# Will this change to a Trainium2 kernel pass its check?

The kernel runs 3 model parts in a row (sdxl, openelm, qwen317) on the 8 cores of one Trainium2 chip. It is written with Tile and Bass and kept as a source tree under src/, which a build step joins into one file. The check builds it, runs it in the instruction-level simulator with the race detector on, and compares the outputs with a reference. The source before the change passes.

## The change

~~~diff
--- a/src/common/consts.py
+++ b/src/common/consts.py
@@ -1,23 +1,27 @@
 from src.common.arena import F32, BF16
 from src.common.kernel import Alu
-VECTORS = {}
-ROWS = 0
-for _name, _n in (("sdxl_g_a", 10), ("sdxl_b_a", 10), ("sdxl_g_c", 10), ("sdxl_b_c", 10), ("sdxl_g_m", 10), ("sdxl_b_m", 10),
-                  ("sdxl_b_gate", 5), ("sdxl_b_up", 5), ("openelm_g_a", 12), ("openelm_g_m", 12), ("qwen317_g_m", 16)):
-    VECTORS[_name] = (ROWS, _n)
-    ROWS += _n
+GROUPS = ((("sdxl_g_a", 10), ("sdxl_b_a", 10)),
+          (("sdxl_g_c", 10), ("sdxl_b_c", 10), ("sdxl_g_m", 10), ("sdxl_b_m", 10), ("sdxl_b_gate", 5), ("sdxl_b_up", 5),
+           ("openelm_g_a", 12), ("openelm_g_m", 12), ("qwen317_g_m", 16)))
+VECTORS, ROWS = {}, [0, 0]
+for _g, _names in enumerate(GROUPS):
+    for _name, _n in _names:
+        VECTORS[_name] = (_g, ROWS[_g], _n)
+        ROWS[_g] += _n
 REGIONS = [
     ("ident", 130048, [128, 128], BF16, "setup", "end"),
     ("pair2", 130560, [128, 128], F32, "setup", "end"),
     ("pair4", 131072, [128, 128], F32, "setup", "end"),
-    ("vecs", 131584, [128, 128], F32, "s_self", "end"),
-    ("vstage", 132096, [128, 128], BF16, "setup", "s_self"),
+    ("vecs0", 131584, [128, 20], F32, "s_self", "s_self"),
+    ("vecs1", 131680, [128, 90], F32, "s_rows", "end"),
+    ("vstage0", 132096, [128, 128], BF16, "setup", "s_self"),
+    ("vstage1", 206720, [128, 128], BF16, "setup", "s_rows"),
     ("epsc", 211904, [128, 2], F32, "setup", "end"),
     ("identf", 211968, [128, 128], F32, "setup", "end"),
 ]
 def make(k):
     t, pool = k.t, k.pool
-    identf, pair2, pair4 = t["identf"], t["pair2"], t["pair4"]
+    identf = t["identf"]
     k.eps = {}
     for i, e in enumerate((1e-5, 1e-6)):
         k.eps[e] = t["epsc"][:, i:i + 1]
@@ -38,23 +42,25 @@
     pool.tensor_copy(t["permE"][:, :].rearrange("p (q m t) -> p q m t", q=4, m=2), identf[:, :].rearrange("p (m q t) -> p q m t", m=2, q=4))
     pool.memset(t["permQ"][:, :], 0.0)
     pool.tensor_copy(t["permQ"][:, :].rearrange("p (q m t) -> p q m t", q=4, m=2)[:, :, 0], identf[:, 0:64].rearrange("p (q t) -> p q t", q=4))
-def small_loads(k):
-    out = []
-    for name, (row, n) in VECTORS.items():
+def small_loads(k, group):
+    out, stage = [], k.t[f"vstage{group}"]
+    for name, (g, row, n) in VECTORS.items():
+        if g != group:
+            continue
         src = k.ins[name].rearrange("(k p) -> k p", p=128)
         if name.startswith("openelm"):
             src = k.ins[name].rearrange("(q j p) -> j q p", p=128, j=3)
-        out.append((k.t["vstage"], k.t["vstage"][row:row + n, :], src))
+        out.append((stage, stage[row:row + n, :], src))
     return out
-def turn_vectors(s):
-    t, n = s.k.t, ROWS
-    ps = s.k.pair[3][:, 1, :].bitcast(BF16)
-    m = s.pe.did(s.pe.eng.transpose(ps[:, 0:n], t["vstage"][0:n, :], t["ident"][0:n, 0:n]))
+def turn_vectors(s, group, bank):
+    t, n = s.k.t, ROWS[group]
+    ps = bank.bitcast(BF16)
+    m = s.pe.did(s.pe.eng.transpose(ps[:, 0:n], t[f"vstage{group}"][0:n, :], t["ident"][0:n, 0:n]))
     def copy():
         s.dve.wait(s.pe, m)
-        return s.dve.did(s.dve.eng.tensor_copy(t["vecs"][:, 0:n], ps[:, 0:n]))
+        return s.dve.did(s.dve.eng.tensor_copy(t[f"vecs{group}"][:, 0:n], ps[:, 0:n]))
     return copy
 def vec(k, name, i=0, n=1):
-    row, _ = VECTORS[name]
-    return k.t["vecs"][:, row + i:row + i + n]
+    group, row, _ = VECTORS[name]
+    return k.t[f"vecs{group}"][:, row + i:row + i + n]
 
--- a/src/common/setup.py
+++ b/src/common/setup.py
@@ -1,21 +1,23 @@
 import concourse.bass as bass
 from src.common import consts
-def small_loads(k):
+def own_rows(k):
     t, ins, pid = k.t, k.ins, k.pid
-    out = consts.small_loads(k)
-    own = lambda ap, pattern, **n: ap.rearrange(pattern, **n)[bass.ds(pid, 1)]
+    out = []
     for c in range(2):
         for h in range(2):
             p0 = 64 * c + 32 * h
             out.append((t["xr"], t["xr"][p0:p0 + 32, :], ins["sdxl_x"][bass.ds(pid * 32 + 256 * h, 32), 640 * c:640 * c + 640]))
-        for i, n in enumerate(("sdxl_b_o", "sdxl_b_co", "sdxl_b_down")):
+    for i, n in enumerate(("sdxl_b_o", "sdxl_b_co", "sdxl_b_down")):
+        for c in range(2):
             out.append((t["bias3"], t["bias3"][64 * c:64 * c + 64, i, :], ins[n][640 * c:640 * c + 640].unsqueeze(0).broadcast_to([64, 640])))
     return out
+def burst(k, name, eng, loads):
+    sem = k.tc.alloc_semaphore(name)
+    tensors = {id(t): t for t, _, _ in loads}
+    with k.tc.tile_critical(name=name, done={(sem, 16 * len(loads)): [t[:] for t in tensors.values()]}):
+        for _, part, source in loads:
+            eng.dma_start(out=part, in_=source).then_inc(sem, 16)
 def load(k, more):
-    loads = small_loads(k) + more
-    sem = k.tc.alloc_semaphore("small")
-    tensors = {id(t): t for t, _, _ in loads}
-    with k.tc.tile_critical(name="small", done={(sem, 16 * len(loads)): [t[:] for t in tensors.values()]}):
-        for _, part, source in loads:
-            k.act.dma_start(out=part, in_=source).then_inc(sem, 16)
+    burst(k, "small_act", k.act, consts.small_loads(k, 0))
+    burst(k, "small_pool", k.pool, own_rows(k) + consts.small_loads(k, 1) + more)
 
--- a/src/common/stream.py
+++ b/src/common/stream.py
@@ -5,11 +5,11 @@
     def __init__(self, k, loads):
         self.k, self.loads, self.i = k, loads, 0
         self.sems = [k.tc.alloc_semaphore(f"stream{i}") for i in range(RING)]
-    def go(self, *steps, hold=None):
+    def go(self, *steps, hold=()):
         k, done, counts = self.k, {}, [0] * RING
         with k.tc.tile_critical(name="stream_" + steps[0], done=done):
-            if hold is not None:
-                k.sp.keepalive_nop([k.sp.lower_ap(k.t[hold][:])])
+            for name in hold:
+                k.sp.keepalive_nop([k.sp.lower_ap(k.t[name][:])])
             for step in steps:
                 for tensor, part, source in self.loads[step]:
                     r = self.i % RING
@@ -19,6 +19,5 @@
                     counts[r] += 16
                     done.setdefault((self.sems[r], counts[r]), []).append(tensor[:])
                     self.i += 1
-            if hold is not None:
-                done[self.sems[r], counts[r]].append(k.t[hold][:])
+            done[self.sems[r], counts[r]].extend(k.t[name][:] for name in hold)
 
--- a/src/main.py
+++ b/src/main.py
@@ -5,7 +5,6 @@
 from src.openelm import attn as e_attn, ffn as e_ffn, hand_over, loads as e_loads, plan as e_plan, qkv as e_qkv, tables
 from src.qwen317 import ffn as q_ffn, intake as q_intake, loads as q_loads, plan as q_plan
 from src.sdxl import attn, cross_kv, ffn, intake, ln1, loads as s_loads, plan as s_plan, rows
-from src.common.exchange import all_gather
 STEPS = ["setup", "s_self", "s_ckv", "s_mix", "s_rows", "s_ag", "s_ffn", "s_rs", "e_in", "e_kv", "e_attn", "e_ag", "e_ffn", "e_rs",
          "q_in", "q_ag", "q_ffn", "q_rs", "q_sum", "end"]
 ALL8, FOUR = ("core_a", "core_b", "hbm"), ("core_a", "core_b")
@@ -26,29 +25,33 @@
     setup.load(k, tables.small_loads(k))
     consts.make(k)
     k.pool.memset(t["mixS"][:], 0.0)
+    intake.run(k)
+    consts.make_more(k)
+    tables.make(k)
     with section(k, "self") as s:
         attn.run(s, ln1.run(s))
     attn.exchange(k)
-    intake.run(k)
-    consts.make_more(k)
-    tables.make(k)
     cross_kv.run(k)
     cross_kv.exchange(k)
-    stream.go("wcq", "wco", "up", hold="mixR")
+    stream.go("wcq", "wco", "gate", hold=["mixR", "ckR", "cvR"])
     rows.run(k)
-    all_gather(k, [(t["h3R"][:], t["h3S"][:].rearrange("p k n -> p (k n)"))])
-    stream.go("down", "e_qkv", "e_wo", hold="h3R")
+    ffn.gather(k)
+    stream.go("up", "down", "e_qkv", "e_wo", hold=["h3R"])
     ffn.run(k)
     ffn.exchange(k)
     hand_over.run(k)
     e_qkv.exchange(k)
     hand_over.copy_out(k)
-    stream.go("e_up", "e_down", hold="kvR")
+    stream.go("e_up", "e_down", hold=["kvR", "y0R"])
     e_attn.run(k)
+    e_ffn.gather(k)
+    stream.go("q_up", "q_down", hold=["e_hR"])
     e_ffn.run(k)
-    stream.go("q_up", "q_down", hold="e_rsR")
+    e_ffn.exchange(k)
     q_intake.run(k)
+    q_ffn.gather(k)
     q_ffn.run(k)
+    q_ffn.exchange(k)
     q_intake.copy_out(k)
     q_ffn.finish(k)
 
--- a/src/openelm/attn.py
+++ b/src/openelm/attn.py
@@ -60,5 +60,5 @@
         s.ready(s.dve, d, t["e_hS"])
         s.finished(s.pe, *(t[x] for x in ("e_qT", "kvR", "ident", "identf", "pair4", "e_mask", "e_v", "e_P", "e_PT", "e_mT", "e_wo", "resid", "e_xn", "ste")), *k.pair)
         s.finished(s.act, *(t[x] for x in ("e_P", "e_PT", "e_mT", "e_xn", "ste", "epsc")), *k.pair)
-        s.finished(s.dve, *(t[x] for x in ("e_v", "e_P", "e_xn", "ste", "vecs", "resid")), *k.pair)
+        s.finished(s.dve, *(t[x] for x in ("e_v", "e_P", "e_xn", "ste", "vecs1", "resid")), *k.pair)
 
--- a/src/openelm/ffn.py
+++ b/src/openelm/ffn.py
@@ -41,7 +41,6 @@
         s.ready(dve, dve.n, src)
 def run(k):
     t = k.t
-    all_gather(k, [(t["e_hR"][:], t["e_hS"][:].rearrange("p k n -> p (k n)"))])
     with section(k, "openelm_ffn") as s:
         s.act.eng.preload_act_table(Act.Silu)
         banks = Banks(s)
@@ -49,6 +48,11 @@
         s.finished(s.pe, t["e_hR"], t["e_wg"], t["e_wu"], t["e_wdn"], t["e_hid"])
         s.finished(s.act, t["e_sil"], *k.pair)
         s.finished(s.dve, t["e_sil"], t["e_hid"], *k.pair)
+def gather(k):
+    t = k.t
+    all_gather(k, [(t["e_hR"][:], t["e_hS"][:].rearrange("p k n -> p (k n)"))])
+def exchange(k):
+    t = k.t
     scatter_sums(k, t["e_rsR"], [t["e_rsS0"], t["e_rsS1"]], 4)
 def finish(s):
     t, pe, dve = s.k.t, s.pe, s.dve
--- a/src/openelm/hand_over.py
+++ b/src/openelm/hand_over.py
@@ -15,7 +15,7 @@
         qkv.turn(s, qkv.rotate(s, n))
         s.finished(s.pe, *(t[x] for x in ("rsR", "identf", "ident", "permS", "pair4", "resid", "y0", "e_hT", "e_wqkv", "e_rot", "e_xn", "ste")), *k.pair)
         s.finished(s.act, *(t[x] for x in ("e_xn", "ste", "epsc", "e_q5")), *k.pair)
-        s.finished(s.dve, *(t[x] for x in ("e_xn", "ste", "vecs", "e_hT", "resid", "e_q5", "e_rot", "e_sq", "e_tmp", "e_tab", "e_qT")), *k.pair)
+        s.finished(s.dve, *(t[x] for x in ("e_xn", "ste", "vecs1", "e_hT", "resid", "e_q5", "e_rot", "e_sq", "e_tmp", "e_tab", "e_qT")), *k.pair)
         s.finished(s.pool, *(t[x] for x in ("e_q5", "e_tmp", "e_tab")))
 def copy_out(k):
     t = k.t
--- a/src/qwen317/ffn.py
+++ b/src/qwen317/ffn.py
@@ -51,15 +51,19 @@
         lane, out = (dve, act)[n % 2], t[f"q_rsS{n}"]
         lane.wait(pe, c)
         s.ready(lane, lane.did(lane.eng.tensor_copy(out[:], ps) if lane is dve else lane.eng.copy(out[:], ps)), out)
+def gather(k):
+    t = k.t
+    all_gather(k, [(t["q_hR"][:], t["q_hS"][:].rearrange("p a n -> p (a n)"))])
 def run(k):
     t = k.t
-    all_gather(k, [(t["q_hR"][:], t["q_hS"][:].rearrange("p a n -> p (a n)"))])
     with section(k, "qwen_ffn") as s:
         s.act.eng.preload_act_table(Act.Silu)
         down(s, up(s, gains(s)))
         s.finished(s.pe, t["q_hT"], t["q_wg"], t["q_wu"], t["q_hn"], t["q_hid"], t["q_wdn"], t["ident"])
-        s.finished(s.act, t["q_hR"], t["q_hT"], t["vecs"], t["q_sil"], *k.pair)
-        s.finished(s.dve, t["q_hR"], t["q_hT"], t["vecs"], t["q_sil"], t["q_hn"], t["q_hid"], *k.pair)
+        s.finished(s.act, t["q_hR"], t["q_hT"], t["vecs1"], t["q_sil"], *k.pair)
+        s.finished(s.dve, t["q_hR"], t["q_hT"], t["vecs1"], t["q_sil"], t["q_hn"], t["q_hid"], *k.pair)
+def exchange(k):
+    t = k.t
     rows = lambda n: t["q_rsR"][16 * n:16 * n + 16]
     send(k, [(rows(n), t[f"q_rsS{n}"][:], "rearrange", "R (S t) f -> S t R f", {}) for n in range(4)], [t["q_rsR"][:]])
 def finish(k):
--- a/src/sdxl/attn.py
+++ b/src/sdxl/attn.py
@@ -93,8 +93,8 @@
     heads.turn(9)
     heads.mix(4)
     s.finished(s.pe, *(t[n] for n in ("s_wq", "s_wk", "s_wv", "hT", "qT", "kT", "v", "PT", "ident")), k.pair[1], k.pair[2], k.pair[3])
-    s.finished(s.act, *(t[n] for n in ("qT", "v", "P", "PT", "mixS", "hT", "junk", "st1", "st2", "vecs", "epsc", "x1", "x3")), *k.pair)
-    s.finished(s.dve, *(t[n] for n in ("kT", "v", "P", "PT", "hT", "st1", "st2", "vecs", "x0", "x1", "x2", "x3", "xn0", "xn1", "xn2", "xn3")), *k.pair)
+    s.finished(s.act, *(t[n] for n in ("qT", "v", "P", "PT", "mixS", "hT", "junk", "st1", "st2", "vecs0", "epsc", "x1", "x3")), *k.pair)
+    s.finished(s.dve, *(t[n] for n in ("kT", "v", "P", "PT", "hT", "st1", "st2", "vecs0", "x0", "x1", "x2", "x3", "xn0", "xn1", "xn2", "xn3")), *k.pair)
 def exchange(k):
     t = k.t
     send(k, [(t["mixR"][:].rearrange("p s (r u) -> p s r u", r=8), t["mixS"][:], "rearrange", "R p S s u -> S p s R u", {})], [t["mixR"][:]])
--- a/src/sdxl/ffn.py
+++ b/src/sdxl/ffn.py
@@ -1,29 +1,35 @@
 from src.common.banks import Banks
 from src.common.consts import vec
-from src.common.exchange import scatter_sums
+from src.common.exchange import all_gather, scatter_sums
 from src.common.kernel import Act, Alu
 from src.common.order import section
 def up(s, banks):
     t, pe, act, dve = s.k.t, s.pe, s.act, s.dve
     h3 = t["h3R"][:].rearrange("p r (k m t) -> p k m r t", k=10, m=4)
-    done = []
-    for i in range(5):
-        counts, taken = [], [banks.take(), banks.take()]
-        for (_, ps), w in zip(taken, (t["s_wg"], t["s_wu"])):
-            for kk in range(10):
-                inst = pe.eng.matmul(ps, w[:, kk, 128 * i:128 * i + 128], h3[:, kk], start=kk == 0, stop=kk == 9)
-            counts.append(pe.did(inst))
-        (gq, gp), (uq, up_) = taken
-        gel = t["gel"][:, i % 2, :]
-        act.wait(pe, counts[0])
+    gates, ups, done = {}, {}, []
+    def product(out, w, i):
+        q, ps = banks.take()
+        for kk in range(10):
+            inst = pe.eng.matmul(ps, w[:, kk, 128 * i:128 * i + 128], h3[:, kk], start=kk == 0, stop=kk == 9)
+        out[i] = q, ps, pe.did(inst)
+    def hidden(i):
+        (gq, gp, g), (uq, up_, u), gel = gates[i], ups[i], t["gel"][:, i % 2, :]
+        act.wait(pe, g)
         if i > 1:
             act.wait(dve, done[i - 2])
         a = act.did(act.eng.activation(gel, gp, Act.Gelu_apprx_tanh, bias=vec(s.k, "sdxl_b_gate", i)))
         banks.read(gq, act, a)
-        dve.wait(pe, counts[1])
+        dve.wait(pe, u)
         dve.wait(act, a)
         done.append(dve.did(dve.eng.scalar_tensor_tensor(out=t["hid"][:, i, :], in0=up_, scalar=vec(s.k, "sdxl_b_up", i), in1=gel, op0=Alu.add, op1=Alu.mult)))
         banks.read(uq, dve, done[i])
+    for i in range(3):
+        product(gates, t["s_wg"], i)
+    for i in range(5):
+        product(ups, t["s_wu"], i)
+        hidden(i)
+        if i + 3 < 5:
+            product(gates, t["s_wg"], i + 3)
     return done
 def down(s, banks, hid):
     t, pe, act, dve = s.k.t, s.pe, s.act, s.dve
@@ -50,8 +56,11 @@
         hid = up(s, banks)
         down(s, banks, hid)
         s.finished(s.pe, t["h3R"], t["s_wg"], t["s_wu"], t["s_wdn"], t["hid"])
-        s.finished(s.act, t["gel"], t["vecs"], *k.pair)
-        s.finished(s.dve, t["gel"], t["hid"], t["vecs"], *k.pair)
+        s.finished(s.act, t["gel"], t["vecs1"], *k.pair)
+        s.finished(s.dve, t["gel"], t["hid"], t["vecs1"], *k.pair)
+def gather(k):
+    t = k.t
+    all_gather(k, [(t["h3R"][:], t["h3S"][:].rearrange("p k n -> p (k n)"))])
 def exchange(k):
     scatter_sums(k, k.t["rsR"], [k.t[f"rsS{m}"] for m in range(4)], 2)
 def finish(s):
--- a/src/sdxl/ln1.py
+++ b/src/sdxl/ln1.py
@@ -51,7 +51,7 @@
 def run(s):
     n, normed = {}, {}
     s.act.eng.preload_act_table_set("natural_log_exp_and_others")
-    copy = turn_vectors(s)
+    copy = turn_vectors(s, 0, s.k.pair[3][:, 1, :])
     n[0] = stats_dve(s, 0)
     n[1] = stats_act(s, 1)
     n[2] = stats_dve(s, 2)
@@ -63,6 +63,6 @@
     normed[2] = normalize(s, 2, n[2])
     normed[3] = normalize(s, 3, n[3])
     second = turn(s, 1, normed)
-    s.finished(s.pe, *(s.k.t[f"xn{j}"] for j in range(4)), s.k.t["ident"], s.k.t["vstage"])
+    s.finished(s.pe, *(s.k.t[f"xn{j}"] for j in range(4)), s.k.t["ident"], s.k.t["vstage0"])
     return first, second
 
--- a/src/sdxl/loads.py
+++ b/src/sdxl/loads.py
@@ -16,7 +16,9 @@
     for n in ("cq", "co"):
         w = tiles(ins["sdxl_w_" + n])
         out["w" + n] = [(t["s_w" + n], t["s_w" + n][:, 5 * i:5 * i + 5, :], w[:, 5 * i:5 * i + 5, :]) for i in range(2)]
-    out["up"] = [(t["s_wg"], t["s_wg"][:], tiles(ins["sdxl_w_gate"])), (t["s_wu"], t["s_wu"][:], tiles(ins["sdxl_w_up"]))]
+    for n in ("gate", "up"):
+        dst, w = t["s_w" + n[0]], tiles(ins["sdxl_w_" + n])
+        out[n] = [(dst, dst[:, 5 * i:5 * i + 5, :], w[:, 5 * i:5 * i + 5, :]) for i in range(2)]
     out["down"] = [(t["s_wdn"], t["s_wdn"][:], tiles(ins["sdxl_w_down"]))]
     return out
 
--- a/src/sdxl/plan.py
+++ b/src/sdxl/plan.py
@@ -35,7 +35,7 @@
     ("xr", 204800, [128, 640], BF16, "setup", "s_ckv"),
     ("mem", 111360, [128, 2048], BF16, "setup", "s_ckv"),
     ("memT", 115456, [128, 16, 128], BF16, "s_ckv", "s_ckv"),
-    ("ckvS", 206080, [128, 320], BF16, "s_ckv", "s_ckv"),
+    ("ckvS", 146432, [128, 320], BF16, "s_ckv", "s_ckv"),
     ("ckT", 147456, [128, 10, 128], BF16, "s_rows", "s_rows"),
     ("c_xn", 150016, [128, 640], BF16, "s_rows", "s_rows"),
     ("h2T", 151296, [128, 10, 64], BF16, "s_rows", "s_rows"),
--- a/src/sdxl/rows.py
+++ b/src/sdxl/rows.py
@@ -1,3 +1,4 @@
+from src.common.consts import turn_vectors
 from src.common.fold import halves, layer_norm, project, turn
 from src.common.kernel import Alu
 from src.common.order import section
@@ -11,7 +12,9 @@
         parts = lambda i: 64 if i % 3 == 2 else 128
         n = project(s, k.pair[0], lambda i: t["mixR"][0:parts(i), i % 3, 64 * (i // 3):64 * (i // 3) + 64],
                     lambda i: t["s_wo"][0:parts(i), i, :], range(12), resid=t["resid"])
+        copy = turn_vectors(s, 1, k.pair[3][:, 1, :])
         n = layer_norm(s, k.pair[0], n, t["c_xn"], t["stl"], k.pair[1][:, 0, :])
+        copy()
         kept = keep(s, k.pair[0], 1)
         n = turn(s, t["c_xn"], n, t["h2T"], k.pair[1][:, 1, :], "sdxl_g_c", "sdxl_b_c")
         keys = cross_kv.turn_keys(s, k.pair[3])
@@ -24,7 +27,7 @@
         n = turn(s, t["f_xn"], n, t["h3S"], k.pair[1][:, 1, :], "sdxl_g_m", "sdxl_b_m")
         s.ready(s.dve, n, t["h3S"])
         s.finished(s.pe, *(t[x] for x in ("mixR", "s_wo", "resid", "identf", "ident", "pair2", "h2T", "s_wcq", "s_wco", "ckR", "cq", "cqT", "ckT",
-                                          "cvR", "cP", "cPT", "cmT", "c_xn", "f_xn", "stl")), *k.pair)
+                                          "cvR", "cP", "cPT", "cmT", "c_xn", "f_xn", "stl", "vstage1")), *k.pair)
         s.finished(s.act, *(t[x] for x in ("cq", "stl", "epsc", "stc", "cP", "cPT", "cmT")))
-        s.finished(s.dve, *(t[x] for x in ("resid", "bias3", "vecs", "h2T", "cq", "cqT", "ckT", "stc", "stl", "cP", "cPT", "cmT", "c_xn", "f_xn")), *k.pair)
+        s.finished(s.dve, *(t[x] for x in ("resid", "bias3", "vecs1", "h2T", "cq", "cqT", "ckT", "stc", "stl", "cP", "cPT", "cmT", "c_xn", "f_xn")), *k.pair)
 
~~~

## Review

The diff adds turn_vectors(s, 1, k.pair[3][:, 1, :]) and copy() to src/sdxl/rows.py between project and turn_keys, so a PSUM bank and the DVE order are in question. What else in rows.py uses k.pair[3], and in which order is work issued around the hunk?

~~~text
$ cat -n src/sdxl/rows.py | sed -n '1,32p'
1	from src.common.fold import halves, layer_norm, project, turn
2	from src.common.kernel import Alu
3	from src.common.order import section
4	from src.sdxl import cross, cross_kv
5	def keep(s, pair, i):
6	    t, dve = s.k.t, s.dve
7	    return dve.did(dve.eng.tensor_tensor(out=halves(t["resid"][:]), in0=pair[:, :, 0:320], in1=halves(t["bias3"][:, i, :]), op=Alu.add))
8	def run(k):
9	    t = k.t
10	    with section(k, "rows") as s:
11	        parts = lambda i: 64 if i % 3 == 2 else 128
12	        n = project(s, k.pair[0], lambda i: t["mixR"][0:parts(i), i % 3, 64 * (i // 3):64 * (i // 3) + 64],
13	                    lambda i: t["s_wo"][0:parts(i), i, :], range(12), resid=t["resid"])
14	        n = layer_norm(s, k.pair[0], n, t["c_xn"], t["stl"], k.pair[1][:, 0, :])
15	        kept = keep(s, k.pair[0], 1)
16	        n = turn(s, t["c_xn"], n, t["h2T"], k.pair[1][:, 1, :], "sdxl_g_c", "sdxl_b_c")
17	        keys = cross_kv.turn_keys(s, k.pair[3])
18	        q = cross.queries(s, n, keys)
19	        cross.attend(s, q, keys)
20	        s.pe.wait(s.dve, kept)
21	        n = project(s, k.pair[0], lambda i: t["cmT"][:, i, :], lambda i: t["s_wco"][:, i, :], range(10), resid=t["resid"])
22	        n = layer_norm(s, k.pair[0], n, t["f_xn"], t["stl"], k.pair[1][:, 0, :])
23	        kept = keep(s, k.pair[0], 2)
24	        n = turn(s, t["f_xn"], n, t["h3S"], k.pair[1][:, 1, :], "sdxl_g_m", "sdxl_b_m")
25	        s.ready(s.dve, n, t["h3S"])
26	        s.finished(s.pe, *(t[x] for x in ("mixR", "s_wo", "resid", "identf", "ident", "pair2", "h2T", "s_wcq", "s_wco", "ckR", "cq", "cqT", "ckT",
27	                                          "cvR", "cP", "cPT", "cmT", "c_xn", "f_xn", "stl")), *k.pair)
28	        s.finished(s.act, *(t[x] for x in ("cq", "stl", "epsc", "stc", "cP", "cPT", "cmT")))
29	        s.finished(s.dve, *(t[x] for x in ("resid", "bias3", "vecs", "h2T", "cq", "cqT", "ckT", "stc", "stl", "cP", "cPT", "cmT", "c_xn", "f_xn")), *k.pair)
~~~

In rows.py line 17 passes k.pair[3] to cross_kv.turn_keys, and lines 16 and 24 pass vector names to turn, imported from src/common/fold.py. Which engine reads vec there, what does it wait on, and which engine works in layer_norm, between which and turn the new copy() lands?

~~~text
$ cat -n src/common/fold.py | sed -n '1,60p'
1	from src.common.arena import BF16
2	from src.common.consts import vec
3	from src.common.kernel import Act, Alu
4	EPS_LN, EPS_RMS = 1e-5, 1e-6
5	def halves(ap):
6	    return ap.rearrange("p (a n) -> p a n", a=2)
7	def project(s, pair, lhs, w, steps, resid=None):
8	    pe, t = s.pe, s.k.t
9	    if resid is not None:
10	        for b in range(2):
11	            pe.eng.matmul(pair[:, b, 0:320], t["identf"][:, :], resid[:, 320 * b:320 * b + 320], start=True, stop=False)
12	    for i in steps:
13	        for b in range(2):
14	            for c in range(2):
15	                col = 640 * c + 320 * b
16	                inst = pe.eng.matmul(pair[64 * c:64 * c + 64, b, 0:320], lhs(i), w(i)[:, col:col + 320],
17	                                     start=resid is None and i == steps[0], stop=i == steps[-1])
18	    return pe.did(inst)
19	def layer_norm(s, pair, n, xn, st, small):
20	    k, pe, act, dve = s.k, s.pe, s.act, s.dve
21	    bn, mom, tot = st[:, 0:12].rearrange("p (a b) -> p a b", b=6), st[:, 12:14], st[:, 14:18]
22	    dve.wait(pe, n)
23	    for b in range(2):
24	        m = dve.did(dve.eng.bn_stats(out=bn[:, b, :], in_=pair[:, b, 0:320]))
25	    dve.wait(dve, m)
26	    dve.wait(dve, dve.did(dve.eng.bn_aggr(out=mom, in_=bn)))
27	    m = dve.did(dve.eng.scalar_tensor_tensor(out=mom[:, 1:2], in0=mom[:, 0:1], scalar=mom[:, 0:1], in1=mom[:, 1:2], op0=Alu.mult, op1=Alu.add))
28	    pe.wait(dve, m)
29	    m = pe.did(pe.eng.matmul(small[:, 0:2], k.t["pair2"][:, :], mom, start=True, stop=True))
30	    dve.wait(pe, m)
31	    dve.wait(dve, dve.did(dve.eng.tensor_copy(tot[:, 0:2], small[:, 0:2])))
32	    m = dve.did(dve.eng.scalar_tensor_tensor(out=tot[:, 2:3], in0=tot[:, 0:1], scalar=tot[:, 0:1], in1=tot[:, 1:2], op0=Alu.mult, op1=Alu.subtract))
33	    act.wait(dve, m)
34	    r = tot[:, 3:4]
35	    act.wait(act, act.did(act.eng.activation(r, tot[:, 2:3], Act.Ln, scale=-1.0, bias=k.eps[EPS_LN])))
36	    m = act.did(act.eng.activation(r, r, Act.Exp, scale=-0.5))
37	    dve.wait(act, m)
38	    return dve.did(dve.eng.tensor_scalar(out=halves(xn[:]), in0=pair[:, :, 0:320], scalar1=tot[:, 0:1], scalar2=r, op0=Alu.subtract, op1=Alu.mult))
39	def turn(s, xn, n, out, bank, gain, bias):
40	    k, pe, act, dve = s.k, s.pe, s.act, s.dve
41	    ps = bank.bitcast(BF16)[:, 0:640].rearrange("p (j n) -> p j n", j=5)
42	    pe.wait(dve, n)
43	    for j in range(5):
44	        inst = pe.eng.transpose(ps[:, j, :], xn[:, 128 * j:128 * j + 128], k.t["ident"][:, :])
45	    m = pe.did(inst)
46	    dve.wait(pe, m)
47	    for c in range(2):
48	        for j in range(5):
49	            m = dve.did(dve.eng.tensor_scalar(out=out[:, 5 * c + j, :], in0=ps[:, j, 64 * c:64 * c + 64], scalar1=vec(k, gain, 5 * c + j),
50	                                              scalar2=vec(k, bias, 5 * c + j), op0=Alu.mult, op1=Alu.add))
51	    return m
~~~

In fold.py line 49 DVE reads vec; line 42 makes PE wait for n, the count of line 38, taken before copy(), and line 46 waits for PE only. So DVE's vecs1 write-to-read order and PE's reuse of k.pair[3] after copy() are open. Which lines of cross_kv.py write that pair, and where do turn_keys' waits stand?

~~~text
$ grep -rnE '^' src/sdxl/cross_kv.py
1:from src.common.arena import BF16
2:from src.common.exchange import all_gather
3:from src.common.order import section
4:def run(k):
5:    t = k.t
6:    with section(k, "cross_kv") as s:
7:        pe, act, dve = s.pe, s.act, s.dve
8:        put = []
9:        for half in range(2):
10:            ps = k.pair[3][:, half, :].bitcast(BF16).rearrange("p (k n) -> p k n", k=8)
11:            for i in range(8):
12:                kk = 8 * half + i
13:                inst = pe.eng.transpose(ps[:, i, :], t["mem"][:, 128 * kk:128 * kk + 128], t["ident"][:, :])
14:            n = pe.did(inst)
15:            lane, out = (act, dve)[half], t["memT"][:, 8 * half:8 * half + 8, :]
16:            lane.wait(pe, n)
17:            put.append((lane, lane.did(lane.eng.tensor_copy(out, ps) if half else lane.eng.copy(out, ps))))
18:        ps = k.pair[2][:, 0, 0:320].rearrange("p (a n) -> p a n", a=2)
19:        for kk in range(16):
20:            pe.wait(*put[kk // 8])
21:            inst = pe.eng.matmul(ps, t["memT"][:, kk, :], t["s_wckv"][:, :, kk, :], start=kk == 0, stop=kk == 15)
22:        n = pe.did(inst)
23:        act.wait(pe, n)
24:        act.did(act.eng.copy(t["ckvS"][:, :], k.pair[2][:, 0, 0:320]))
25:        s.finished(pe, t["mem"], t["memT"], t["s_wckv"], t["ident"])
26:        s.finished(act, t["memT"], t["ckvS"], k.pair[3], k.pair[2])
27:        s.finished(dve, t["memT"], k.pair[3])
28:def exchange(k):
29:    t = k.t
30:    all_gather(k, [(t["ckR"][:], t["ckvS"][:, 0:160]), (t["cvR"][:], t["ckvS"][:, 160:320])])
31:def turn_keys(s, pair):
32:    t, pe, dve = s.k.t, s.pe, s.dve
33:    ck = t["ckR"][:].rearrange("p r f -> p (r f)")
34:    for part, n in ((0, 8), (1, 2)):
35:        ps = pair[:, part, :].bitcast(BF16).rearrange("p (k n) -> p k n", k=8)
36:        for i in range(n):
37:            b = 8 * part + i
38:            inst = pe.eng.transpose(ps[:, i, :], ck[:, 128 * b:128 * b + 128], t["ident"][:, :])
39:        dve.wait(pe, pe.did(inst))
40:        m = dve.did(dve.eng.tensor_copy(t["ckT"][:, 8 * part:8 * part + n, :], ps[:, 0:n, :]))
(41 lines in all)
~~~

In cross_kv.py lines 34-38 turn_keys transposes into pair[:, 1, :] for part 1 with no PE wait, the bank where turn_vectors puts the 90 new columns that copy() reads on DVE. The file src/common/order.py, source of section, holds wait and did: does pe.wait(dve, n) reach just count n?

~~~text
$ cat -n src/common/order.py | sed -n '1,60p'
1	from contextlib import contextmanager
2	class Lane:
3	    def __init__(self, name, eng, sem):
4	        self.name, self.eng, self.sem = name, eng, sem
5	        self.start()
6	    def start(self):
7	        self.n, self.seen = 0, {}
8	    def did(self, inst):
9	        inst.then_inc(self.sem, 1)
10	        self.n += 1
11	        return self.n
12	    def wait(self, lane, n=None):
13	        n = lane.n if n is None else n
14	        if self.seen.get(lane.name, 0) < n:
15	            self.eng.wait_ge(lane.sem, n)
16	            self.seen[lane.name] = n
17	class Section:
18	    def __init__(self, k, done):
19	        self.k, self.done, self.last = k, done, []
20	        self.pe, self.act, self.dve, self.pool = (k.lanes[n] for n in ("pe", "act", "dve", "pool"))
21	        for lane in k.lanes.values():
22	            lane.start()
23	    def ready(self, lane, n, *tensors):
24	        self.done.setdefault((lane.sem, n), []).extend(t[:] for t in tensors)
25	    def finished(self, lane, *tensors):
26	        self.last.append((lane, tensors))
27	    def close(self):
28	        for lane, tensors in self.last:
29	            self.ready(lane, lane.n, *tensors)
30	@contextmanager
31	def section(k, name):
32	    done = {}
33	    with k.tc.tile_critical(name=name, done=done):
34	        s = Section(k, done)
35	        yield s
36	        s.close()
~~~

In order.py lines 12-16 wait emits wait_ge for the given count alone, so pe.wait(dve, n) leaves out copy(), the DVE operation after n; turn_keys part 1 stays unguarded on PE. Does the documentation say whether the race detector reports accesses by missing semaphore order?

~~~text
$ grep -rnE '[Rr]ace (detect|cond)|race_detect|happens-before|vector clock|same engine|in program order' docs
(library or docs, not printed)
~~~

The diff moves ckvS to 146432 and puts vstage1 at 206720, so shared bytes are a second open hazard. Which regions of src/ are placed near 146432 and 206720, and for which steps do they live?

~~~text
$ grep -rnE '\("[A-Za-z0-9_]+", (1[34][0-9]{4}|20[3-9][0-9]{3}|21[0-9]{4}), \[' src
src/sdxl/plan.py:13:    ("permS", 130304, [128, 128], BF16, "setup", "e_in"),
src/sdxl/plan.py:14:    ("stl", 132352, [128, 20], F32, "s_rows", "s_rows"),
src/sdxl/plan.py:15:    ("resid", 133376, [128, 640], F32, "setup", "end"),
src/sdxl/plan.py:16:    ("bias3", 135936, [128, 3, 640], BF16, "setup", "s_rows"),
src/sdxl/plan.py:17:    ("mixR", 139776, [128, 3, 256], BF16, "s_ckv", "s_rows"),
src/sdxl/plan.py:18:    ("ckR", 141312, [128, 8, 160], BF16, "s_ckv", "s_rows"),
src/sdxl/plan.py:19:    ("cvR", 143872, [128, 8, 160], BF16, "s_ckv", "s_rows"),
src/sdxl/plan.py:20:    ("h3R", 146432, [128, 8, 640], BF16, "s_ag", "s_ffn"),
src/sdxl/plan.py:25:    ("junk", 146432, [128, 1280], BF16, "s_self", "s_self"),
src/sdxl/plan.py:26:    ("st1", 132608, [128, 64], F32, "s_self", "s_self"),
src/sdxl/plan.py:27:    ("st2", 132864, [128, 30], F32, "s_self", "s_self"),
src/sdxl/plan.py:35:    ("xr", 204800, [128, 640], BF16, "setup", "s_ckv"),
src/sdxl/plan.py:38:    ("ckvS", 206080, [128, 320], BF16, "s_ckv", "s_ckv"),
src/sdxl/plan.py:39:    ("ckT", 147456, [128, 10, 128], BF16, "s_rows", "s_rows"),
src/sdxl/plan.py:47:    ("stc", 132864, [128, 32], F32, "s_rows", "s_rows"),
src/sdxl/plan.py:53:    ("y0", 204800, [128, 640], BF16, "e_in", "e_kv"),
src/qwen317/plan.py:6:    ("permQ", 211136, [128, 128], BF16, "setup", "q_sum"),
src/common/consts.py:10:    ("ident", 130048, [128, 128], BF16, "setup", "end"),
src/common/consts.py:11:    ("pair2", 130560, [128, 128], F32, "setup", "end"),
src/common/consts.py:12:    ("pair4", 131072, [128, 128], F32, "setup", "end"),
src/common/consts.py:13:    ("vecs", 131584, [128, 128], F32, "s_self", "end"),
src/common/consts.py:14:    ("vstage", 132096, [128, 128], BF16, "setup", "s_self"),
src/common/consts.py:15:    ("epsc", 211904, [128, 2], F32, "setup", "end"),
src/common/consts.py:16:    ("identf", 211968, [128, 128], F32, "setup", "end"),
src/openelm/plan.py:8:    ("e_tab", 207360, [96, 4, 5, 32], F32, "s_ckv", "e_in"),
src/openelm/plan.py:9:    ("e_mask", 209920, [128, 256], BF16, "s_ckv", "e_attn"),
src/openelm/plan.py:10:    ("permE", 210432, [128, 128], BF16, "setup", "q_in"),
src/openelm/plan.py:11:    ("e_cs", 210688, [96, 2, 32], BF16, "setup", "s_ckv"),
src/openelm/plan.py:12:    ("e_g", 210816, [96, 2, 64], BF16, "setup", "s_ckv"),
src/openelm/plan.py:13:    ("e_iq", 211072, [128, 1], F32, "setup", "s_ckv"),
src/openelm/plan.py:15:    ("kvR", 139776, [128, 3, 256], BF16, "e_kv", "e_attn"),
src/openelm/plan.py:16:    ("e_hR", 146432, [128, 8, 384], BF16, "e_ag", "e_ffn"),
src/openelm/plan.py:19:    ("ste", 132352, [128, 32], F32, "e_in", "q_in"),
~~~

In the docs result, line 206 of the PSUM page says unordered accesses by two engines to one bank and quadrant are reported, so the pair[3] overlap is serious. The region list put xr at 204800, e_tab at 207360 and junk, h3R and e_hR at 146432, but showed no weights. Which other tiles in src/sdxl/plan.py span 146432 or 206720, and when?

~~~text
$ cat -n src/sdxl/plan.py | sed -n '1,62p'
1	from src.common.arena import F32, BF16
2	REGIONS = [
3	    ("s_wq", 0, [128, 10, 320], BF16, "setup", "s_self"),
4	    ("s_wk", 6400, [128, 10, 320], BF16, "setup", "s_self"),
5	    ("s_wv", 12800, [128, 10, 320], BF16, "setup", "s_self"),
6	    ("s_wckv", 19200, [128, 2, 16, 160], BF16, "setup", "s_ckv"),
7	    ("s_wo", 29440, [128, 12, 1280], BF16, "setup", "s_rows"),
8	    ("s_wcq", 60160, [128, 10, 1280], BF16, "setup", "s_rows"),
9	    ("s_wco", 85760, [128, 10, 1280], BF16, "setup", "s_rows"),
10	    ("s_wg", 0, [128, 10, 640], BF16, "s_mix", "s_ffn"),
11	    ("s_wu", 12800, [128, 10, 640], BF16, "s_mix", "s_ffn"),
12	    ("s_wdn", 111360, [128, 5, 1280], BF16, "s_ag", "s_ffn"),
13	    ("permS", 130304, [128, 128], BF16, "setup", "e_in"),
14	    ("stl", 132352, [128, 20], F32, "s_rows", "s_rows"),
15	    ("resid", 133376, [128, 640], F32, "setup", "end"),
16	    ("bias3", 135936, [128, 3, 640], BF16, "setup", "s_rows"),
17	    ("mixR", 139776, [128, 3, 256], BF16, "s_ckv", "s_rows"),
18	    ("ckR", 141312, [128, 8, 160], BF16, "s_ckv", "s_rows"),
19	    ("cvR", 143872, [128, 8, 160], BF16, "s_ckv", "s_rows"),
20	    ("h3R", 146432, [128, 8, 640], BF16, "s_ag", "s_ffn"),
21	    ("rsR", 156672, [128, 8, 640], BF16, "s_rs", "e_in"),
22	    ("y0R", 166912, [128, 8, 640], BF16, "e_kv", "q_in"),
23	    *((f"x{j}", 156672 + 2560 * j, [128, 1280], BF16, "setup", "s_self") for j in range(4)),
24	    *((f"xn{j}", 166912 + 2560 * j, [128, 1280], BF16, "s_self", "s_self") for j in range(4)),
25	    ("junk", 146432, [128, 1280], BF16, "s_self", "s_self"),
26	    ("st1", 132608, [128, 64], F32, "s_self", "s_self"),
27	    ("st2", 132864, [128, 30], F32, "s_self", "s_self"),
28	    ("hT", 177152, [128, 10, 512], BF16, "s_self", "s_self"),
29	    ("qT", 187392, [128, 3, 256], BF16, "s_self", "s_self"),
30	    ("kT", 188928, [128, 3, 512], BF16, "s_self", "s_self"),
31	    ("v", 192000, [128, 4, 320], BF16, "s_self", "s_self"),
32	    ("P", 194560, [128, 4, 512], BF16, "s_self", "s_self"),
33	    ("PT", 198656, [128, 2, 4, 256], BF16, "s_self", "s_self"),
34	    ("mixS", 202752, [128, 8, 3, 32], BF16, "setup", "s_ckv"),
35	    ("xr", 204800, [128, 640], BF16, "setup", "s_ckv"),
36	    ("mem", 111360, [128, 2048], BF16, "setup", "s_ckv"),
37	    ("memT", 115456, [128, 16, 128], BF16, "s_ckv", "s_ckv"),
38	    ("ckvS", 206080, [128, 320], BF16, "s_ckv", "s_ckv"),
39	    ("ckT", 147456, [128, 10, 128], BF16, "s_rows", "s_rows"),
40	    ("c_xn", 150016, [128, 640], BF16, "s_rows", "s_rows"),
41	    ("h2T", 151296, [128, 10, 64], BF16, "s_rows", "s_rows"),
42	    ("cq", 152576, [128, 640], BF16, "s_rows", "s_rows"),
43	    ("cqT", 153856, [128, 10, 64], BF16, "s_rows", "s_rows"),
44	    ("cmT", 155136, [128, 10, 64], BF16, "s_rows", "s_rows"),
45	    ("cP", 194560, [128, 10, 128], BF16, "s_rows", "s_rows"),
46	    ("cPT", 197120, [128, 10, 128], BF16, "s_rows", "s_rows"),
47	    ("stc", 132864, [128, 32], F32, "s_rows", "s_rows"),
48	    ("f_xn", 177152, [128, 640], BF16, "s_rows", "s_rows"),
49	    ("h3S", 178432, [128, 10, 64], BF16, "s_rows", "s_ag"),
50	    ("hid", 187392, [128, 5, 512], BF16, "s_ffn", "s_ffn"),
51	    ("gel", 192512, [128, 2, 512], BF16, "s_ffn", "s_ffn"),
52	    *((f"rsS{m}", 194560 + 2560 * m, [128, 1280], BF16, "s_ffn", "s_rs") for m in range(4)),
53	    ("y0", 204800, [128, 640], BF16, "e_in", "e_kv"),
54	]
~~~

In plan.py ckvS ends at 147072 (146432 plus 320 times 2), below ckT at 147456; junk leaves at s_self and h3R begins at s_ag. The xr span, 1280 bytes from 204800, ends at 206080. Still open are openelm and qwen317 tiles at 206720, and q_up loaded before e_ffn.run: where and when do they live?

~~~text
$ grep -rnE '"(e|q)_[A-Za-z0-9{}]+", [0-9]+.*, \[' src
src/qwen317/plan.py:3:    ("q_wg", 0, [128, 16, 768], BF16, "e_ag", "q_ffn"),
src/qwen317/plan.py:4:    ("q_wu", 24576, [128, 16, 768], BF16, "e_ag", "q_ffn"),
src/qwen317/plan.py:5:    ("q_wdn", 105472, [128, 6, 2048], BF16, "e_ag", "q_ffn"),
src/qwen317/plan.py:7:    ("q_hR", 152576, [128, 8, 192], BF16, "q_ag", "q_ffn"),
src/qwen317/plan.py:8:    ("q_rsR", 156672, [64, 8, 512], BF16, "q_rs", "q_sum"),
src/qwen317/plan.py:10:    ("q_xn", 177152, [128, 512], BF16, "q_in", "q_in"),
src/qwen317/plan.py:11:    ("q_hS", 178176, [128, 12, 16], BF16, "q_in", "q_ag"),
src/qwen317/plan.py:12:    ("q_hT", 179200, [128, 16, 128], BF16, "q_ffn", "q_ffn"),
src/qwen317/plan.py:13:    ("q_sil", 183296, [128, 2, 384], BF16, "q_ffn", "q_ffn"),
src/qwen317/plan.py:14:    ("q_hn", 184832, [128, 768], BF16, "q_ffn", "q_ffn"),
src/qwen317/plan.py:15:    ("q_hid", 187392, [128, 6, 128], BF16, "q_ffn", "q_ffn"),
src/qwen317/plan.py:16:    *((f"q_rsS{n}", 194560 + 1024 * n, [128, 512], BF16, "q_ffn", "q_rs") for n in range(4)),
src/openelm/plan.py:3:    ("e_wqkv", 25600, [128, 12, 1152], BF16, "s_ag", "e_in"),
src/openelm/plan.py:4:    ("e_wo", 53248, [128, 6, 1536], BF16, "s_ag", "e_attn"),
src/openelm/plan.py:5:    ("e_wg", 71680, [128, 12, 448], BF16, "e_kv", "e_ffn"),
src/openelm/plan.py:6:    ("e_wu", 82432, [128, 12, 448], BF16, "e_kv", "e_ffn"),
src/openelm/plan.py:7:    ("e_wdn", 93184, [112, 4, 1536], BF16, "e_kv", "e_ffn"),
src/openelm/plan.py:8:    ("e_tab", 207360, [96, 4, 5, 32], F32, "s_ckv", "e_in"),
src/openelm/plan.py:9:    ("e_mask", 209920, [128, 256], BF16, "s_ckv", "e_attn"),
src/openelm/plan.py:11:    ("e_cs", 210688, [96, 2, 32], BF16, "setup", "s_ckv"),
src/openelm/plan.py:12:    ("e_g", 210816, [96, 2, 64], BF16, "setup", "s_ckv"),
src/openelm/plan.py:13:    ("e_iq", 211072, [128, 1], F32, "setup", "s_ckv"),
src/openelm/plan.py:14:    ("e_ik", 201728, [128, 256], F32, "s_ckv", "s_ckv"),
src/openelm/plan.py:16:    ("e_hR", 146432, [128, 8, 384], BF16, "e_ag", "e_ffn"),
src/openelm/plan.py:17:    ("e_rsR", 156672, [128, 8, 384], BF16, "e_rs", "q_in"),
src/openelm/plan.py:20:    ("e_xn", 177152, [128, 384], BF16, "e_in", "e_attn"),
src/openelm/plan.py:21:    ("e_hT", 178176, [128, 12, 32], BF16, "e_in", "e_in"),
src/openelm/plan.py:22:    ("e_q5", 179200, [96, 5, 64], F32, "e_in", "e_in"),
src/openelm/plan.py:23:    ("e_tmp", 180480, [96, 4, 5, 32], F32, "e_in", "e_in"),
src/openelm/plan.py:24:    ("e_rot", 183040, [96, 6, 64], BF16, "e_in", "e_in"),
src/openelm/plan.py:25:    ("e_kvS", 183808, [128, 96], BF16, "e_in", "e_kv"),
src/openelm/plan.py:26:    ("e_qT", 184064, [64, 3, 128], BF16, "e_in", "e_attn"),
src/openelm/plan.py:27:    ("e_v", 184832, [128, 3, 2, 64], BF16, "e_attn", "e_attn"),
src/openelm/plan.py:28:    ("e_P", 185600, [128, 3, 256], BF16, "e_attn", "e_attn"),
src/openelm/plan.py:29:    ("e_sq", 187392, [96, 5, 64], F32, "e_in", "e_in"),
src/openelm/plan.py:30:    ("e_PT", 187392, [128, 3, 2, 128], BF16, "e_attn", "e_attn"),
src/openelm/plan.py:31:    ("e_mT", 188928, [128, 6, 32], BF16, "e_attn", "e_attn"),
src/openelm/plan.py:32:    ("e_hS", 189440, [128, 12, 32], BF16, "e_attn", "e_ag"),
src/openelm/plan.py:33:    ("e_hid", 190208, [112, 4, 256], BF16, "e_ffn", "e_ffn"),
src/openelm/plan.py:34:    ("e_sil", 192512, [112, 2, 256], BF16, "e_ffn", "e_ffn"),
(41 lines in all)
~~~

The list closes q_up: q_wg, q_wu and q_wdn share no bytes with e_wg, e_wu or e_wdn. It opens another hazard: e_ik covers 201728 to 202752 from s_ckv, and PT from 198656 plus 4096 also ends at 202752, while tables.make now precedes attn.run. How does src/common/arena.py, imported by consts.py, place regions and order or refuse such a use?

~~~text
$ grep -rnE '^' src/common/arena.py
1:from concourse import mybir
2:F32, BF16 = mybir.dt.float32, mybir.dt.bfloat16
3:SLAB = 212480
4:SIZE = {F32: 4, BF16: 2}
5:class Arena:
6:    def __init__(self, nc, steps):
7:        self.nc, self.steps, self.regions, self.at = nc, steps, [], {}
8:        slab = nc.alloc_sbuf_tensor("arena", [128, SLAB // 4], F32)
9:        self.base = nc.lookup_mloc(slab).addr
10:        self.pair = [nc.alloc_psum_tensor(f"pair{i}", [128, 2, 512], F32) for i in range(4)]
11:    def place(self, name, offset, shape, dtype, first, last):
12:        size = SIZE[dtype]
13:        for n in shape[1:]:
14:            size *= n
15:        a, b = self.steps.index(first), self.steps.index(last)
16:        assert a <= b and name not in self.at, f"{name}: {first} comes after {last}, or a name used twice"
17:        assert offset % 32 == 0 and offset + size <= SLAB, f"{name}: [{offset}, {offset + size}) does not fit"
18:        for other, lo, hi, c, d in self.regions:
19:            clash = offset < hi and lo < offset + size and a <= d and c <= b
20:            assert not clash, f"{name} and {other} share bytes while both are live"
21:        self.regions.append((name, offset, offset + size, a, b))
22:        self.at[name] = self.nc.alloc_sbuf_tensor_at(name, list(shape), dtype, offset=self.base + offset)
23:    def place_all(self, table):
24:        for row in table:
25:            self.place(*row)
26:    def __getitem__(self, name):
27:        return self.at[name]
~~~

In arena.py lines 18-22 place compares byte ranges and declared steps, not program order, and then puts tensors at fixed offsets, so e_ik and PT pass the check whatever the program order is. Whether e_ik outlives tables.make then decides that hazard. Which lines of src/ write and read e_ik, and does any of them come after attn.run overwrites PT?

~~~text
$ grep -rnE 'e_ik|tables\.make|"PT"' src
src/main.py:34:    tables.make(k)
src/sdxl/attn.py:48:            out = t["PT"][:, hd % 2]
src/sdxl/attn.py:60:            inst = s.pe.eng.matmul(mp[rows, :], t["v"][:, kt, 64 * hd:64 * hd + 64], t["PT"][:, hd % 2, kt, :], start=kt == 0, stop=kt == 3)
src/sdxl/attn.py:95:    s.finished(s.pe, *(t[n] for n in ("s_wq", "s_wk", "s_wv", "hT", "qT", "kT", "v", "PT", "ident")), k.pair[1], k.pair[2], k.pair[3])
src/sdxl/attn.py:96:    s.finished(s.act, *(t[n] for n in ("qT", "v", "P", "PT", "mixS", "hT", "junk", "st1", "st2", "vecs", "epsc", "x1", "x3")), *k.pair)
src/sdxl/attn.py:97:    s.finished(s.dve, *(t[n] for n in ("kT", "v", "P", "PT", "hT", "st1", "st2", "vecs", "x0", "x1", "x2", "x3", "xn0", "xn1", "xn2", "xn3")), *k.pair)
src/sdxl/plan.py:33:    ("PT", 198656, [128, 2, 4, 256], BF16, "s_self", "s_self"),
src/openelm/tables.py:22:    pool.iota(t["e_ik"][:], pattern=[[16, 8], [128, 2], [1, 16]], base=0, channel_multiplier=0, allow_small_or_imprecise_dtypes=True)
src/openelm/tables.py:23:    pool.tensor_scalar(out=t["e_mask"][:], in0=t["e_ik"][:], scalar1=t["e_iq"][:, 0:1], scalar2=-1e30, op0=Alu.is_gt, op1=Alu.mult)
src/openelm/plan.py:14:    ("e_ik", 201728, [128, 256], F32, "s_ckv", "s_ckv"),
~~~

Tables.py lines 22-23 are the listed uses of e_ik, both on Pool and before attn.run in the new order, so no later read finds PT bytes; Tile's wait between them stays unread. The pair[3] pair weighs most. Does the library's PsumBankConflict cover a PE write against a DVE read, and on what condition?

~~~text
$ grep -rnE 'PsumBankConflict|bank conflict|BankConflict' lib/concourse
(library or docs, not printed)
~~~

The grep did not show the condition itself; it pointed to lib/concourse/race_detector.pyi line 44, where PsumBankConflict is a subclass of RaceCondition, and to race_detector.py line 12. What do the lines around that class say about which pairs of accesses are reported, and how same-engine pairs such as DVE's vecs1 write and scalar read are treated?

~~~text
$ cat -n lib/concourse/race_detector.pyi | sed -n '1,80p'
(library or docs, not printed)
~~~

The stub's lines 44-49 say that two engines on one PSUM bank and quadrant with nothing ordering them are reported, reads included, whatever the bytes; they did not say how DVE's own vecs1 write and read are treated, which stays open. PE's part 1 transposes against the DVE read in copy() meet that condition. Does the check on the changed kernel report it?

## Verdict

1. The change splits the vectors: in rows.py turn_vectors(s, 1, k.pair[3][:, 1, :]) has PE write that bank, and copy() has DVE read it after layer_norm.
2. Before, rows.py's first use of that bank was turn_keys (line 17). cross_kv.py lines 34-38 transpose part 1 into the same bank with no PE wait.
3. Now the last PE wait on DVE before it is turn's pe.wait(dve, n), fold.py line 42. That n is the count of fold.py line 38, and copy() is the next DVE count. order.py lines 12-16 wait for the given count alone. PE's later wait on kept (rows.py line 20) comes after turn_keys. Nothing orders DVE's read before PE's part 1 write: this fires, as race_detector.pyi lines 44-49 describe.
4. Closed: vecs0 and vecs1 fit below 132096; ckvS, 146432 to 147072, meets junk, h3R and ckT in no shared step (arena.py lines 18-20, plan.py). q_up, q_down share no bytes with live e_ffn weights by the printed plans.
5. Open, weighed lower: DVE reads vecs1 in turn after its own copy() with no explicit DVE wait; e_ik and PT share bytes in a reversed order, with Tile's wait unread; the Pool queue with small_pool, the stream holds and the done counts were not opened, so a refusal or deadlock is possible but less likely.
6. Outcome: data race on pair[3], bank 1.

Forecast: data race.

## The check

~~~text
tile_stack_sdxl_openelm_qwen317.py: 33 modules, 1364 lines
E   concourse.bass_interp.WorkerRaceCondition: Worker process crashed during simulation: 1 (exit code 1), 2 (exit code 1), 3 (exit code 1), 4 (exit code 1), 5 (exit code 1), 6 (exit code 1), 7 (exit code 1), 8 (exit code 1)
E   Worker 1 raised bass_rust.RaceCondition: Single-core race (core 0)
E   READ(timed_kernel/vecs1_105) without proper synchronization with prior op WRITE(timed_kernel/vecs1_105) which is DVE instruction #73, but this READ is only synchronized with DVE instructions through #72.
E   Prior Instruction I-935 : DVE TensorCopy wait:S[lane_act]>=45 out=[dt.float32@timed_kernel/vecs1_105_set:[[90, 128], [1, 90]]] in=[dt.bfloat16@pair3_set+1024:[[2048, 128], [1, 90]]]  update:S[lane_dve]++1 layer=timed_kernel
E   Current Instruction I-944 : DVE TensorScalarPtr wait:S[lane_pe]>=55 out=[dt.bfloat16@timed_kernel/h2T_154_set:[[640, 128], [1, 64]]] in=[dt.bfloat16@pair1_set+1024:[[2048, 128], [1, 64]], dt.float32@timed_kernel/vecs1_105_set:[[90, 128], [1, 1]], dt.float32@timed_kernel/vecs1_105_set+10:[[90, 128], [1, 1]]] op0=AluOpType.mult reverse0=False op1=AluOpType.add reverse1=False apply_transpose=False is_tensor_scalar_addr=False is_scalar_tensor_tensor=False is_tensor_tensor_scan=False negate_second_output=False  update:S[lane_dve]++1 layer=timed_kernel
E   Prior WRITE AP: PhysicalAccessPattern(ap=[[90, 128], [1, 90]], offset=0, dtype=dt.float32, dynamic_ap_info=None, memref='timed_kernel/vecs1_105', memsetref='timed_kernel/vecs1_105_set', shape_register=None, bass_ap=None)
E   Current READ AP: PhysicalAccessPattern(ap=[[90, 128], [1, 1]], offset=0, dtype=dt.float32, dynamic_ap_info=None, memref='timed_kernel/vecs1_105', memsetref='timed_kernel/vecs1_105_set', shape_register=None, bass_ap=None)
E   Shadow view of prior WRITE:717
E   Shadow view of current READ:724
E   Prior Instruction Traceback:
E     File "test_sim_stack_sdxl_openelm_qwen317.py", line 1161, in test_tile_stack_sdxl_openelm_qwen317
E       _rtest()
E     File "test_sim_stack_sdxl_openelm_qwen317.py", line 867, in test_tile_stack_sdxl_openelm_qwen317
E       _ret = tile_stack_sdxl_openelm_qwen317_kernel(tc, ins, outs)
E     File "src/main.py:37, in tile_stack_sdxl_openelm_qwen317_kernel
E       sdxl_rows__run(k)
E     File "src/sdxl/rows.py:17, in sdxl_rows__run
E       copy()
E     File "src/common/consts.py:61, in copy
E       return s.dve.did(s.dve.eng.tensor_copy(t[f"vecs{group}"][:, 0:n], ps[:, 0:n]))
E   Current Instruction Traceback:
E     File "test_sim_stack_sdxl_openelm_qwen317.py", line 1161, in test_tile_stack_sdxl_openelm_qwen317
E       _rtest()
E     File "test_sim_stack_sdxl_openelm_qwen317.py", line 867, in test_tile_stack_sdxl_openelm_qwen317
E       _ret = tile_stack_sdxl_openelm_qwen317_kernel(tc, ins, outs)
E     File "src/main.py:37, in tile_stack_sdxl_openelm_qwen317_kernel
E       sdxl_rows__run(k)
E     File "src/sdxl/rows.py:19, in sdxl_rows__run
E       n = common_fold__turn(s, t["c_xn"], n, t["h2T"], k.pair[1][:, 1, :], "sdxl_g_c", "sdxl_b_c")
E     File "src/common/fold.py:49, in common_fold__turn
E       m = dve.did(dve.eng.tensor_scalar(out=out[:, 5 * c + j, :], in0=ps[:, j, 64 * c:64 * c + 64], scalar1=common_consts__vec(k, gain, 5 * c + j),
E   caused by RuntimeError: in instruction I-944: OpDebugInfo(OpDebugInfoData { op_name: None, tensorizer_id: None, filename: Some("tile_stack_sdxl_openelm_qwen317.py"), lineno: Some(245), bass_funcname: Some("common_fold__turn"), kernel_name: Some("test_tile_stack_sdxl_openelm_qwen317:timed_kernel"), 
E   (The other workers' errors are in this exception's `raised`, and on stderr.)
1 failed
~~~

## Finding the cause

The check did report a data race, yet on vecs1: DVE instruction I-944 (fold.py line 49) reads what I-935 (copy, rows.py line 17 in the message) wrote, synchronized through DVE #72 of #73. The hazard left open as lower was named, not pair[3]. Does rows.py now discard the count of copy() and hand turn the older n?

~~~text
$ cat -n src/sdxl/rows.py | sed -n '8,34p'
8	    return dve.did(dve.eng.tensor_tensor(out=halves(t["resid"][:]), in0=pair[:, :, 0:320], in1=halves(t["bias3"][:, i, :]), op=Alu.add))
9	def run(k):
10	    t = k.t
11	    with section(k, "rows") as s:
12	        parts = lambda i: 64 if i % 3 == 2 else 128
13	        n = project(s, k.pair[0], lambda i: t["mixR"][0:parts(i), i % 3, 64 * (i // 3):64 * (i // 3) + 64],
14	                    lambda i: t["s_wo"][0:parts(i), i, :], range(12), resid=t["resid"])
15	        copy = turn_vectors(s, 1, k.pair[3][:, 1, :])
16	        n = layer_norm(s, k.pair[0], n, t["c_xn"], t["stl"], k.pair[1][:, 0, :])
17	        copy()
18	        kept = keep(s, k.pair[0], 1)
19	        n = turn(s, t["c_xn"], n, t["h2T"], k.pair[1][:, 1, :], "sdxl_g_c", "sdxl_b_c")
20	        keys = cross_kv.turn_keys(s, k.pair[3])
21	        q = cross.queries(s, n, keys)
22	        cross.attend(s, q, keys)
23	        s.pe.wait(s.dve, kept)
24	        n = project(s, k.pair[0], lambda i: t["cmT"][:, i, :], lambda i: t["s_wco"][:, i, :], range(10), resid=t["resid"])
25	        n = layer_norm(s, k.pair[0], n, t["f_xn"], t["stl"], k.pair[1][:, 0, :])
26	        kept = keep(s, k.pair[0], 2)
27	        n = turn(s, t["f_xn"], n, t["h3S"], k.pair[1][:, 1, :], "sdxl_g_m", "sdxl_b_m")
28	        s.ready(s.dve, n, t["h3S"])
29	        s.finished(s.pe, *(t[x] for x in ("mixR", "s_wo", "resid", "identf", "ident", "pair2", "h2T", "s_wcq", "s_wco", "ckR", "cq", "cqT", "ckT",
30	                                          "cvR", "cP", "cPT", "cmT", "c_xn", "f_xn", "stl", "vstage1")), *k.pair)
31	        s.finished(s.act, *(t[x] for x in ("cq", "stl", "epsc", "stc", "cP", "cPT", "cmT")))
32	        s.finished(s.dve, *(t[x] for x in ("resid", "bias3", "vecs1", "h2T", "cq", "cqT", "ckT", "stc", "stl", "cP", "cPT", "cmT", "c_xn", "f_xn")), *k.pair)
~~~

The lines answer yes: rows.py line 17 calls copy() and drops its count, while line 19 hands turn the count of layer_norm from line 16. The same lost count leaves turn_keys' second bank (line 20) without an order after copy(). Does handing copy()'s count to turn clear the reported read of vecs1 and let the check finish?

The message names DVE I-944, the first tensor_scalar of turn (fold.py line 49), reading vecs1 that DVE I-935, the tensor_copy of copy(), writes as #73, while the read is synchronized through #72. In rows.py line 16, n is the count of layer_norm's last DVE operation, #72; the change's line 17 calls copy() and discards its count, #73. Then turn makes PE wait for n (fold.py line 42), transposes, and makes DVE wait for PE (line 46), so the chain from DVE over PE to DVE carries #72 alone. The same chain leaves turn_keys part 1 on PE (cross_kv.py lines 34-38) unordered after copy()'s read of k.pair[3][:, 1, :]. Taking copy()'s count as n puts both behind #73.

~~~diff
--- a/src/sdxl/rows.py
+++ b/src/sdxl/rows.py
@@ -14,7 +14,7 @@
                     lambda i: t["s_wo"][0:parts(i), i, :], range(12), resid=t["resid"])
         copy = turn_vectors(s, 1, k.pair[3][:, 1, :])
         n = layer_norm(s, k.pair[0], n, t["c_xn"], t["stl"], k.pair[1][:, 0, :])
-        copy()
+        n = copy()
         kept = keep(s, k.pair[0], 1)
         n = turn(s, t["c_xn"], n, t["h2T"], k.pair[1][:, 1, :], "sdxl_g_c", "sdxl_b_c")
         keys = cross_kv.turn_keys(s, k.pair[3])
~~~

The vecs1 report and the unordered use of k.pair[3] bank 1 should both be gone, since PE waits for #73 before turn's transposes. The check likely passes; a further fault in the reordered gathers, stream holds or Pool loads, which were not read, is possible but less likely.

~~~text
tile_stack_sdxl_openelm_qwen317.py: 33 modules, 1364 lines
Relative error of output 0 in the simulator: 5.079e-03
Relative error of output 1 in the simulator: 6.381e-03
Relative error of output 2 in the simulator: 7.505e-03
1 passed
~~~

## Why

In src/sdxl/rows.py the change calls copy(), whose write of vecs1 the report numbers DVE #73, but hands turn the older count of layer_norm. In src/common/fold.py turn makes PE wait for that count and DVE wait for PE, so DVE's first read of vecs1 was synchronized only through #72, as worker 1's report says. With `n = copy()` the check passed. That edit also orders turn_keys' reuse of k.pair[3] bank 1 after copy(), so the runs do not isolate that second hazard.

The forecast, data race, held, but the verdict placed it on k.pair[3] and weighed vecs1 lower; the report named vecs1.

In rows.py, turn's vector read failed when the section wrote vecs1 after the count handed to turn, and held when the section wrote no vector tile or turn received the write's count.

Read before the verdict: src/sdxl/rows.py:1-32, src/common/fold.py:1-60, src/common/order.py:1-60, src/sdxl/plan.py:1-62, lib/concourse/race_detector.pyi:1-80.
